# Will this change to a Trainium2 kernel pass its check?

The kernel runs 3 model parts in a row (qformer, siglip, santa) on the 8 cores of one Trainium2 chip. It is written with Tile and Bass and kept as a source tree under src/, which a build step joins into one file. The check builds it, runs it in the instruction-level simulator with the race detector on, and compares the outputs with a reference. The source before the change passes.

## The change

~~~diff
--- a/src/common/norm.py
+++ b/src/common/norm.py
@@ -33,5 +33,6 @@
     kit = s.kit
     if engine == "act":
         return s.op("act", after, kit.act.activation, out, in_, ACT.Identity, bias=stats.nm, scale=stats.rs)
-    return s.op("dve", after, kit.dve.tensor_scalar, out, in_, stats.mv[:, 0:1], stats.rs, ALU.subtract, ALU.mult)
+    call = s.engines[engine].tensor_scalar
+    return s.op(engine, after, call, out, in_, stats.mv[:, 0:1], stats.rs, ALU.subtract, ALU.mult)
 
--- a/src/common/stream.py
+++ b/src/common/stream.py
@@ -35,6 +35,8 @@
     return name, tensor, [(tensor[:, :, :], src.rearrange("(k p) n -> p k n", p=128))]
 def by_blocks(name, tensor, src):
     return name, tensor, [(tensor[:, :, :], src.rearrange("(p k) n -> p k n", p=128))]
+def column(tensor, dst, src):
+    return tensor, dst, src.rearrange("(p k) -> p k", p=128)
 def row(tensor, src, at=0):
     rows, n = tensor.shape[0], src.shape[0]
     src = src.unsqueeze(0)
--- a/src/qformer/config.py
+++ b/src/qformer/config.py
@@ -1,5 +1,6 @@
 DIM = 768
 TILES = DIM // 128
+NEXT = DIM + 384
 HALF = 128
 POSITIONS = 256
 HEAD = 64
--- a/src/qformer/fold.py
+++ b/src/qformer/fold.py
@@ -19,5 +19,8 @@
     first, second = plan.y0[:, CHUNKS[0]], plan.y0[:, CHUNKS[1]]
     stats = plan.stats.view(3, 32)
     root, _ = statistics(s, stats, [first, second, first], eps, [[rows[0]], [rows[1]], []])
-    return normalize(s, "dve", stats, plan.xn0[:, :], plan.y0[:, :], [root])
+    return [
+        normalize(s, "dve", stats, plan.xn0[:, : c.DIM], plan.y0[:, :], [root]),
+        normalize(s, "pool", stats, plan.xn0[:, c.DIM :], first, [root]),
+    ]
 
--- a/src/qformer/layer.py
+++ b/src/qformer/layer.py
@@ -145,8 +145,8 @@
         warm(s, 20, 1)
         done = fold.hand_over(s, plan, after.EPS, rows)
         s.keep(rows, plan.y0)
-        s.keep([done], plan.xn0)
-        s.banks([done], 0, 1, 5, 6)
+        s.keep(done, plan.xn0)
+        s.banks(done, 0, 1, 5, 6)
         s.rest(plan.parts, plan.rows, plan.y0, plan.g_m, plan.b_m, *plan.stats.tensors[:4])
         s.rest(consts.fold, consts.power, consts.zeros)
     stream.batch("w_down b of siglip", gate)
--- a/src/qformer/loads.py
+++ b/src/qformer/loads.py
@@ -1,4 +1,4 @@
-from src.common.stream import by_blocks, by_rows, row
+from src.common.stream import by_blocks, by_rows, column, row
 from src.qformer import config as c
 def early_vectors(kit, plan):
     ins = kit.ins
@@ -32,7 +32,7 @@
     return [(tensor, tensor[:, 0:1], src[0:128].unsqueeze(1)), (tensor, tensor[0:64, 1:2], src[128:192].unsqueeze(1))]
 def columns(ins, tensor, name):
     for i, kind in enumerate("gb"):
-        yield tensor, tensor[:, i, :], ins[f"qformer_{kind}_{name}"].rearrange("(p k) -> p k", p=128)
+        yield column(tensor, tensor[:, i, :], ins[f"qformer_{kind}_{name}"])
 def mix_rows(dst, src):
     grouped = src.rearrange("(g j) n -> j g n", j=c.COLS)
     pairs = src.rearrange("(j h r) n -> h r j n", h=2, r=c.COLS)
--- a/src/qformer/plan.py
+++ b/src/qformer/plan.py
@@ -73,8 +73,8 @@
                 "mixT2": bf(128, c.TILES, c.HALF),
                 "part": bf(128, c.DIM),
                 "parts": bf(128, c.DIM),
-                "xn0": bf(32, c.DIM),
-                "all_xn0": bf(128, 2, c.DIM),
+                "xn0": bf(32, c.NEXT),
+                "all_xn0": bf(128, 2, c.NEXT),
                 "y0": bf(32, c.DIM),
                 "all_y0": bf(128, 2, c.DIM),
             },
--- a/src/santa/attention.py
+++ b/src/santa/attention.py
@@ -3,16 +3,16 @@
 from src.santa import config as c
 LAST = slice(0, c.KEYS - 256)
 NEW = slice(64, 64 + c.BLOCK)
-def past_keys(s, plan, groups, banks, engine):
+def past_keys(s, plan, pairs, banks, engine):
     marks = []
-    for n, number in zip(groups, banks):
-        bank = s.kit.bf16(number)[:, : 3 * c.PAST].rearrange("p (b s) -> p b s", b=3)
-        moves = []
-        for i in range(3):
-            moves += [(bank[:, i, j * 128 : (j + 1) * 128], plan.k[:, 3 * n + i, j, :]) for j in range(2)]
-            moves.append((bank[:, i, 256:320], plan.k[0:64, 3 * n + i, 2, :]))
-        done = flips(s, moves)
-        marks.append(copy(s, engine, plan.kT[:, 3 * n : 3 * n + 3, : c.PAST], bank, [done]))
+    for m, number in zip(pairs, banks):
+        bank = s.kit.bf16(number)[:, : 5 * 128]
+        done = flips(s, [(bank[:, j * 128 : (j + 1) * 128], plan.k[:, m, j, :]) for j in range(5)])
+        for i in range(2):
+            out = plan.kT[:, 2 * m + i, : c.PAST].rearrange("p (n j) -> p j n", j=5)
+            in_ = bank.rearrange("p (j i n) -> p i j n", j=5, i=2)[:, i, :, :]
+            last = copy(s, engine, out, in_, [done])
+        marks.append(last)
     return marks
 def spread(s, plan):
     kit, thin = s.kit, c.THIN
@@ -52,7 +52,7 @@
         done = inverse(s, soft, slice(n, n + 1), [exps[n]], rows)
         shared = share(s, "dve", soft, n, p, [done], rows)
         cols = slice(128 * n, 128 * n + rows.stop)
-        moves = [(turned[:, j, cols], p[:, j * 128 : (j + 1) * 128]) for j in range(2)]
+        moves = [(turned[:, j, cols], p[:, j:256:2]) for j in range(2)]
         flipped = flips(s, [*moves, (turned[LAST, 2, cols], p[:, 256 : c.KEYS])], [shared])
     first = copy(s, "dve", plan.pT[:, 0:2, :], turned[:, 0:2, :], [flipped])
     last = copy(s, "act", plan.pT[LAST, 2, :], turned[LAST, 2, :], [flipped, first])
--- a/src/santa/layer.py
+++ b/src/santa/layer.py
@@ -6,16 +6,18 @@
 def columns(kit, plan, wires, received):
     with section(kit, "santa_project") as s:
         blank = s.op("pool", (), kit.pool.memset, plan.q[:, :, :], 0.0)
-        keys = attention.past_keys(s, plan, (2, 3), (0, 1), "act")
+        columns = s.op("pool", (), kit.pool.tensor_copy, plan.norm[:, :, :], plan.norm16[:, :, :])
+        joined = project.join(s, plan)
+        keys = attention.past_keys(s, plan, (4, 5), (0, 1), "act")
         warm(s, 6, 4)
         project.start(s, plan)
-        arrived = project.arrive(s, plan, received)
-        sent = project.project(s, plan, arrived)
+        arrived = project.arrive(s, plan, received, columns)
+        sent = project.project(s, plan, arrived, joined)
         s.keep([sent], plan.sent)
         s.keep([blank], plan.q)
         s.banks(keys, 0, 1)
         s.banks([sent], 2, 4, 5, 6)
-        s.rest(received, plan.hT, plan.w, plan.b, plan.k, plan.kT, plan.pack.cols)
+        s.rest(received, plan.hT, plan.w, plan.w_kv, plan.b, plan.k, plan.kT, plan.norm, plan.norm16)
         s.rest(kit.consts.eye, kit.consts.ones, kit.consts.zeros)
     wires.post("qkv", [scatter(plan.received[:, :, :], plan.sent[:, :], "R (S b) n -> S b R n")])
 def attend(kit, plan, wires):
--- a/src/santa/loads.py
+++ b/src/santa/loads.py
@@ -1,23 +1,19 @@
-from src.common.stream import by_rows, row
+from src.common.stream import by_rows, column, row
 from src.santa import config as c
 def source(kit, plan):
     ins = kit.ins
-    for name, dst in (("k", plan.k), ("v", plan.v)):
-        past = ins[f"santa_{name}_past"]
-        pairs = past[:, 0, 0:256, :].rearrange("b (p j) e -> p b j e", j=2)
-        rest = past[:, 0, 256:320, :].rearrange("b s e -> s b e")
-        yield f"{name} of santa", dst, [(dst[:, :, 0:2, :], pairs), (dst[0:64, :, 2, :], rest)]
-    parts, at = [], 0
-    for name in ("w_q", "w_k", "w_v"):
-        src = ins["santa_" + name].rearrange("(k p) n -> p k n", p=128)
-        parts.append((plan.w[:, :, at : at + src.shape[2]], src))
-        at += src.shape[2]
-    yield "w_qkv of santa", plan.w, parts
+    k, v = (ins[f"santa_{name}_past"][:, 0, :, :] for name in "kv")
+    yield "k of santa", plan.k, [(plan.k[:, :, :, :], k.rearrange("(m i) (p j) e -> (i p) m j e", i=2, j=5))]
+    pairs, rest = v[:, 0:256, :].rearrange("b (p j) e -> p b j e", j=2), v[:, 256:320, :].rearrange("b s e -> s b e")
+    yield "v of santa", plan.v, [(plan.v[:, :, 0:2, :], pairs), (plan.v[0:64, :, 2, :], rest)]
+    blocks = lambda name: ins["santa_" + name].rearrange("(p k) n -> p k n", p=128)
+    yield "w_kv of santa", plan.w_kv, [(plan.w_kv[:, i, :, :], blocks(name)) for i, name in enumerate(("w_k", "w_v"))]
+    yield "w_q of santa", plan.w, [(plan.w[:, :, 0 : c.COLS], blocks("w_q"))]
     yield by_rows("w_o of santa", plan.w_o, ins["santa_w_o"])
 def late_vectors(kit, plan):
-    ins, pack = kit.ins, plan.pack
-    for name in ("g_a", "b_a"):
-        yield from pack.load_flat(name + " of santa", ins["santa_" + name])
+    ins = kit.ins
+    for i, name in enumerate(("g_a", "b_a")):
+        yield column(plan.norm16, plan.norm16[:, i, :], ins["santa_" + name])
     yield row(plan.b_o, ins["santa_b_o"])
     for name, at in (("b_q", 0), ("b_k", c.COLS), ("b_v", c.COLS + c.THIN)):
         yield row(plan.b, ins["santa_" + name], at=at)
--- a/src/santa/plan.py
+++ b/src/santa/plan.py
@@ -2,12 +2,13 @@
 from src.common.softmax import Soft
 from src.santa import config as c
 class Plan:
-    def __init__(self, kit, vec_at, pack):
+    def __init__(self, kit, vec_at):
         bf = lambda *shape: (list(shape), BF16)
         lay = kit.line_up
         for name, tensor in {
             **lay("a4", {"t_w": bf(128, c.TILES, c.COLS + 2 * c.THIN)}),
-            **lay("a3", {"t_k": bf(128, c.BLOCK, 3, 128), "t_v": bf(128, c.BLOCK, 3, 128)}),
+            **lay("a2", {"w_kv": bf(128, 2, c.TILES, c.THIN)}),
+            **lay("a3", {"t_k": bf(128, 6, 5, 128), "t_v": bf(128, c.BLOCK, 3, 128)}),
             **lay("act", {"t_kT": bf(128, c.BLOCK, c.KEYS), "t_w_o": bf(128, c.TILES, c.COLS)}),
             **lay("kv", {"t_hT": bf(128, c.TILES, c.ROWS), "t_q": bf(128, c.BLOCK, 32), "k_row": bf(c.BLOCK, 128)}),
             **lay("row", {"t_p": bf(128, 2, c.KEYS), "t_pT": bf(128, 3, c.BLOCK * c.HEADS)}),
@@ -20,16 +21,16 @@
                     "t_all_mix": bf(128, 8, c.HEADS * c.BLOCK),
                     "t_y2": bf(c.ROWS, c.COLS),
                 },
-                at=20352,
+                at=21504,
             ),
             **lay("out", {"t_all_y2": bf(c.ROWS, 8, c.COLS)}),
         }.items():
             setattr(self, name.removeprefix("t_"), tensor)
-        self.pack = pack
         rows = {"t_b": bf(1, c.COLS + 2 * c.THIN), "t_b_o": bf(1, c.COLS)}
+        rows |= {"t_norm16": bf(128, 2, c.TILES), "t_norm": ([128, 2, c.TILES], F32)}
         rows |= {"own": bf(2, 32), "far": bf(2, 6, c.BLOCK), "own32": ([2, 32], F32), "far32": ([2, 6, c.BLOCK], F32)}
-        self.b, self.b_o, self.own, self.far, self.own32, self.far32 = lay("vec", rows, vec_at).values()
-        self.soft = Soft(kit, "sa", "vec", vec_at + 1856, 128, 2)
+        self.b, self.b_o, self.norm16, self.norm, self.own, self.far, self.own32, self.far32 = lay("vec", rows, vec_at).values()
+        self.soft = Soft(kit, "sa", "vec", vec_at + 2048, 128, 2)
     def posts(self, before):
         return {
             "y1": [before.all_y1[:, :, :, :]],
--- a/src/santa/project.py
+++ b/src/santa/project.py
@@ -1,25 +1,27 @@
 from src.common.matmul import affine_col, chain, copy, flips
 from src.santa import config as c
-BANKS = (4, 5, 6)
-ORDER = (0, 3, 1, 2, 4, 9, 10, 5, 11, 6, 12, 7, 8, 13, 15, 14)
+PARTS = ((4, "dve", range(0, 5)), (5, "act", range(5, 10)), (6, "dve", range(10, 16)))
+ORDER = (0, 1, 5, 2, 3, 6, 4, 10, 7, 11, 12, 8, 13, 14, 9, 15)
 def start(s, plan):
     out, n = s.kit.f32(2)[: c.ROWS, : c.COLS + 2 * c.THIN], c.ROWS
     s.op("pe", (), s.kit.pe.matmul, out, s.kit.consts.ones[:, :n], plan.b[:, :], start=True, stop=False)
-def arrive(s, plan, received):
-    kit, marks = s.kit, {}
-    spot = lambda t: kit.bf16(BANKS[t // 3])[:, t % 3 * 128 : t % 3 * 128 + c.ROWS]
-    rows = slice(0, c.ROWS)
-    flipped = [
-        flips(s, [(spot(t), received[rows, t * 128 : (t + 1) * 128]) for t in range(3 * n, 3 * n + 3)]) for n in range(3)
-    ]
-    for t in ORDER:
-        once = t % c.ONCE_TILES
-        cols = plan.pack.col("g_a of santa", t), plan.pack.col("b_a of santa", t)
-        engine = ("dve", "act", "dve")[once // 3]
-        marks[t] = affine_col(s, engine, plan.hT[:, t, :], spot(once), *cols, [flipped[once // 3]])
+def join(s, plan):
+    out = plan.w[:, :, c.COLS :].rearrange("p k (i n) -> p i k n", i=2)
+    return s.op("pool", (), s.kit.pool.tensor_copy, out, plan.w_kv[:, :, :, :])
+def arrive(s, plan, received, columns_done):
+    kit, marks, rows = s.kit, {}, slice(0, c.ROWS)
+    done = []
+    for bank, engine, tiles in PARTS:
+        spots = {t: kit.bf16(bank)[:, k * c.ROWS : (k + 1) * c.ROWS] for k, t in enumerate(tiles)}
+        done.append((spots, engine, flips(s, [(spot, received[rows, t :: c.TILES]) for t, spot in spots.items()])))
+    for spots, engine, flipped in done:
+        for t, spot in spots.items():
+            cols = plan.norm[:, 0, t : t + 1], plan.norm[:, 1, t : t + 1]
+            marks[t] = affine_col(s, engine, plan.hT[:, t, :], spot, *cols, [columns_done, flipped])
     return marks
-def project(s, plan, arrived):
+def project(s, plan, arrived, joined):
     out = s.kit.f32(2)[: c.ROWS, : c.COLS + 2 * c.THIN]
-    done = chain(s, out, [(plan.hT[:, t, :], plan.w[:, t, :]) for t in ORDER], start=False, each=[arrived[t] for t in ORDER])
+    pairs = [(plan.hT[:, t, :], plan.w[:, t, :]) for t in ORDER]
+    done = chain(s, out, pairs, [joined], start=False, each=[arrived[t] for t in ORDER])
     return copy(s, "dve", plan.sent[:, :], out, [done])
 
--- a/src/schedule.py
+++ b/src/schedule.py
@@ -26,7 +26,7 @@
         kit.consts = Consts(kit)
         one = QformerPlan(kit)
         two = SiglipPlan(kit, one.end)
-        three = SantaPlan(kit, two.end, two.pack)
+        three = SantaPlan(kit, two.end)
         loads = [*qformer_source(kit, one), *siglip_source(kit, two), *santa_source(kit, three)]
         vectors = [*qformer_vectors(kit, one, two.pack), *siglip_vectors(kit, two), *santa_vectors(kit, three)]
         stream = Stream(kit, between(loads, vectors, "w_co", "w_v of siglip"))
--- a/src/siglip/attention.py
+++ b/src/siglip/attention.py
@@ -3,17 +3,17 @@
 from src.siglip import config as c
 DIMS = slice(0, c.HEAD)
 UNITS = [(h, i) for h in range(c.HEADS) for i in range(2)]
-def arrive(s, plan, received):
-    kit, flipped, marks = s.kit, [], []
-    banks = (0, 5, 6, 7, 3, 4)
-    for t, bank in enumerate(banks):
-        spots = kit.bf16(bank)[:, 0:256]
-        cut = slice(t * 128, (t + 1) * 128)
-        flipped.append(flips(s, [(spots[:, i * 128 : (i + 1) * 128], received[:, i, cut]) for i in range(2)]))
-    for t in range(c.TILES):
-        once, engine = t % c.ONCE_TILES, ("dve", "act")[t % 2]
-        cols = plan.pack.col("g_a", t), plan.pack.col("b_a", t)
-        marks.append(affine_col(s, engine, plan.hT[:, t, :], kit.bf16(banks[once])[:, 0:256], *cols, [flipped[once]]))
+def arrive(s, plan, received, columns_done):
+    kit, columns, marks = s.kit, plan.norm_a, []
+    banks = (0, 5, 0, 5, 6, 7, 6, 7, 3)
+    spots = [kit.bf16(bank)[:, t // 2 % 2 * 256 : t // 2 % 2 * 256 + 256] for t, bank in enumerate(banks)]
+    flipped = []
+    for t, spot in enumerate(spots):
+        flipped.append(flips(s, [(spot[:, i * 128 : (i + 1) * 128], received[:, i, t :: c.TILES]) for i in range(2)]))
+    for t, spot in enumerate(spots):
+        last = max(k for k in range(c.TILES) if banks[k] == banks[t])
+        cols = columns[:, 0, t : t + 1], columns[:, 1, t : t + 1]
+        marks.append(affine_col(s, ("dve", "act")[t % 2], plan.hT[:, t, :], spot, *cols, [columns_done, flipped[last]]))
     return marks
 def project(s, plan, arrived):
     kit, pack = s.kit, plan.pack
@@ -25,7 +25,7 @@
     q_out = [add_col(s, "dve", plan.q[:, h, :], q[:, h * 256 : (h + 1) * 256], pack.col("b_q", h, DIMS), [q_done], c.SCALE) for h in range(2)]
     k_out = []
     for h, engine in enumerate(("act", "dve")):
-        done = chain(s, k[h], pairs(plan.w_k, h), arrived[-2:])
+        done = chain(s, k[h], pairs(plan.w_k, h))
         k_out.append(add_col(s, engine, plan.k[:, h, :], k[h], pack.col("b_k", h, DIMS), [done]))
     rows = lambda i: [(plan.hT[:, t, i * 128 : (i + 1) * 128], plan.w_v[:, t, :]) for t in range(c.TILES)]
     chain(s, v[:, 0 : c.COLS], rows(0))
--- a/src/siglip/config.py
+++ b/src/siglip/config.py
@@ -1,7 +1,6 @@
 DIM = 1152
 TILES = DIM // 128
 ONCE = 768
-ONCE_TILES = ONCE // 128
 HALF = 128
 POSITIONS = 256
 HEAD = 72
@@ -14,12 +13,11 @@
 SCALE = 0.11785113
 EPS = 1e-6
 PACKED = {
-    **dict.fromkeys(("g_a", "b_a", "g_m", "b_m", "b_up of siglip"), 9),
+    **dict.fromkeys(("g_m", "b_m", "b_up of siglip"), 9),
     "b_q": 2,
     "b_k": 2,
     "b_v": 2,
     "b_up": 6,
-    **dict.fromkeys(("g_a of santa", "b_a of santa"), 16),
 }
 def hidden(m):
     return min(128, HIDDEN - m * 128)
--- a/src/siglip/fold.py
+++ b/src/siglip/fold.py
@@ -21,5 +21,8 @@
         seen = s.op("dve", rows, kit.dve.bn_stats, entry, chunk)
     again = s.op("dve", [seen], kit.dve.tensor_copy, st[:, 0:12], st[:, 12:24])
     root = finish_statistics(s, stats, eps, again)
-    return normalize(s, "dve", stats, plan.xn3[:, :], plan.y1[0:16, :], [root])
+    return [
+        normalize(s, "dve", stats, plan.xn3[:, : c.DIM], plan.y1[0:16, :], [root]),
+        normalize(s, "pool", stats, plan.xn3[:, c.DIM :], plan.y1[0:16, :TWICE], [root]),
+    ]
 
--- a/src/siglip/layer.py
+++ b/src/siglip/layer.py
@@ -7,8 +7,9 @@
 from src.siglip import config as c
 def attend(kit, plan, wires, stream, received):
     with section(kit, "siglip_attention") as s:
+        columns = s.op("pool", (), kit.pool.tensor_copy, plan.norm_a[:, :, :], plan.norm_a16[:, :, :])
         warm(s, 14, 0)
-        arrived = attention.arrive(s, plan, received)
+        arrived = attention.arrive(s, plan, received, columns)
         gate = s.gate(arrived[0])
         q_out, k_out, v_done, scored = attention.project(s, plan, arrived)
         turned, exps, mixed = attention.attend(s, plan, scored, v_done)
@@ -21,7 +22,8 @@
         s.banks([evacuated[1]], 3)
         s.banks([exps[3]], 7, 0)
         s.rest(received, plan.hT, plan.w_q, plan.w_k, plan.w_v, plan.q, plan.k, plan.v, plan.p, plan.pT)
-        s.rest(plan.pack.cols, *plan.soft.tensors, kit.consts.eye, kit.consts.zeros, kit.consts.spill)
+        s.rest(plan.norm_a, plan.norm_a16, plan.pack.cols, *plan.soft.tensors)
+        s.rest(kit.consts.eye, kit.consts.zeros, kit.consts.spill)
     stream.batch("w_o of siglip", gate)
     thin = scatter(plan.all_b[:, :], plan.mix_b[:, :, :], "R i S n -> S (R i) n")
     wires.post("mix3", [scatter(plan.all_a[:, :, :], plan.mix_a[:, :, :], "R p S n -> S p R n"), thin])
@@ -52,21 +54,21 @@
         s.rest(all_y0, plan.x, plan.x1, plan.xn, plan.hmT, plan.hid, plan.all_a, plan.all_b, plan.w_o, plan.w_up, plan.w_down)
         s.rest(plan.b_o, plan.b_down, plan.pack.cols, *plan.stats.tensors)
         s.rest(*kit.consts.close, *kit.consts.quarter, kit.consts.zeros, kit.consts.spill)
-    stream.batch("w_qkv of santa", gate)
+    stream.batch("w_q of santa", gate)
     wires.post("parts3", [scatter(plan.parts[:, :], plan.part[:, :], "R (S r) n -> S (R r) n")])
 def hand_over(kit, plan, wires, next_plan):
     with section(kit, "siglip_fold") as s:
-        keys = keys_ahead.past_keys(s, next_plan, (0, 1), (6, 7), "act")
+        keys = keys_ahead.past_keys(s, next_plan, (0, 1, 2, 3), (6, 7, 1, 5), "act")
         rows = fold.rows(s, plan, (3, 4, 2))
         warm(s, 16, 0)
         done = fold.hand_over(s, plan, after.EPS, rows)
         wide = fold.widen(s, plan, rows)
-        s.keep([done], plan.xn3)
+        s.keep(done, plan.xn3)
         s.keep(rows, plan.y1)
         s.keep([wide], plan.y1_wide)
         s.banks(rows, 3, 4, 2)
-        s.banks([done], 0)
-        s.banks(keys, 6, 7)
+        s.banks(done, 0)
+        s.banks(keys, 6, 7, 1, 5)
         s.rest(plan.parts, plan.y1, next_plan.k, next_plan.kT, *plan.stats.tensors[:4])
         s.rest(kit.consts.fold, kit.consts.eye, kit.consts.power, kit.consts.zeros)
     wires.post("xn3", [gather(plan.all_xn3[:, :], plan.xn3[:, :], "R r n -> S (R r) n")])
--- a/src/siglip/loads.py
+++ b/src/siglip/loads.py
@@ -1,9 +1,9 @@
-from src.common.stream import by_rows, row
+from src.common.stream import by_blocks, by_rows, column, row
 from src.siglip import config as c
 def source(kit, plan):
     ins = kit.ins
     for name in ("w_q", "w_k", "w_v"):
-        yield by_rows(f"{name} of siglip", getattr(plan, name), ins["siglip_" + name])
+        yield by_blocks(f"{name} of siglip", getattr(plan, name), ins["siglip_" + name])
     yield by_rows("w_up of siglip", plan.w_up, ins["siglip_w_up"])
     down, full = ins["siglip_w_down"], (c.HIDDEN_TILES - 1) * 128
     part = lambda a, b: (plan.w_down[:, a:b, :], down[a * 128 : b * 128, :].rearrange("(k p) n -> p k n", p=128))
@@ -18,7 +18,9 @@
     ins, pack = kit.ins, plan.pack
     for name in ("b_q", "b_k"):
         yield pack.load(name, ins["siglip_" + name].rearrange("(h d) -> h d", h=c.HEADS))
-    for name in ("b_v", "g_a", "b_a", "g_m", "b_m"):
+    for i, name in enumerate(("g_a", "b_a")):
+        yield column(plan.norm_a16, plan.norm_a16[:, i, :], ins["siglip_" + name])
+    for name in ("b_v", "g_m", "b_m"):
         yield from pack.load_flat(name, ins["siglip_" + name])
     yield from pack.load_flat("b_up of siglip", ins["siglip_b_up"])
     for name in ("b_o", "b_down"):
--- a/src/siglip/plan.py
+++ b/src/siglip/plan.py
@@ -26,16 +26,18 @@
             **lay("kv", {"s_xn": bf(128, c.DIM), "hmT": bf(128, c.TILES, c.HALF), "s_hid": bf(128, c.HIDDEN_TILES, c.HALF)}),
             **lay("row", {"x": bf(128, c.ONCE), "x1": bf(128, c.DIM)}),
             **lay("wire", {"s_mix_a": bf(128, 8, c.HALF), "s_mix_b": bf(c.THIN, 8, c.HALF), "s_all_a": bf(128, 8, c.HALF),
-                           "s_all_b": bf(128, c.HALF), "s_part": bf(128, c.DIM), "s_parts": bf(128, c.DIM)}, at=20352),
-            **lay("wire", {"xn3": bf(16, c.DIM), "all_xn3": bf(128, c.DIM), "x2_cols": bf(128, 256),
+                           "s_all_b": bf(128, c.HALF), "s_part": bf(128, c.DIM), "s_parts": bf(128, c.DIM)}, at=21504),
+            **lay("wire", {"xn3": bf(16, 2048), "all_xn3": bf(128, 2048), "x2_cols": bf(128, 256),
                            "y1_wide": bf(16, 2048), "y1": bf(32, c.DIM)}),
         }.items():
             setattr(self, name.removeprefix("s_"), tensor)
         self.all_y1 = kit.nc.dram_tensor("all_y1", [2, 8, 16, c.DIM], BF16)
         self.pack = Pack(kit, "pack", vec_at, c.PACKED)
         at = vec_at + Pack.size(sum(c.PACKED.values()))
-        self.b_o, self.b_down = lay("vec", {"s_b_o": bf(1, c.DIM), "s_b_down": bf(1, c.DIM)}, at).values()
-        at += 2 * 2 * c.DIM
+        vectors = {"s_b_o": bf(1, c.DIM), "s_b_down": bf(1, c.DIM)}
+        vectors |= {"s_norm_a16": bf(128, 2, c.TILES), "s_norm_a": ([128, 2, c.TILES], F32)}
+        self.b_o, self.b_down, self.norm_a16, self.norm_a = lay("vec", vectors, at).values()
+        at += 2 * 2 * c.DIM + 64 + 96
         self.soft = Soft(kit, "ss", "vec", at, 128, 4)
         self.stats = Stats(kit, "sn", "vec", at + Soft.size(4), 128, 6)
         self.end = at + Soft.size(4) + Stats.size(6)
~~~

## Review

Nothing has been printed yet beyond the change itself. The change moves tiles in the wire, a3 and vec areas, adds pool operations, and reorders keys. Which files make up src/?

~~~text
$ wc -l src/*
    1 src/NAME
  206 src/build.py
   48 src/common/arena.py
   47 src/common/consts.py
   62 src/common/exchange.py
   17 src/common/kit.py
   45 src/common/matmul.py
   20 src/common/mesh.py
   36 src/common/norm.py
   49 src/common/order.py
   23 src/common/softmax.py
   41 src/common/stream.py
   35 src/common/vectors.py
    6 src/main.py
   58 src/qformer/close.py
   15 src/qformer/config.py
   59 src/qformer/cross.py
   22 src/qformer/fold.py
  158 src/qformer/layer.py
   43 src/qformer/loads.py
   27 src/qformer/mlp.py
  108 src/qformer/plan.py
   86 src/qformer/selfattn.py
   34 src/qformer/source.py
   66 src/santa/attention.py
   12 src/santa/close.py
   15 src/santa/config.py
   47 src/santa/layer.py
   23 src/santa/loads.py
   50 src/santa/plan.py
   24 src/santa/project.py
   80 src/schedule.py
   71 src/siglip/attention.py
   40 src/siglip/close.py
   25 src/siglip/config.py
   24 src/siglip/fold.py
   77 src/siglip/layer.py
   25 src/siglip/loads.py
   29 src/siglip/mlp.py
   49 src/siglip/plan.py
 1903 total
~~~

The file list gives arena.py as a common file. How does arena.py place tiles, and what does it enforce when a zone overflows or when two tiles overlap?

~~~text
$ cat -n src/common/arena.py | sed -n '1,48p'
1	from concourse import mybir
2	BF16, F32 = mybir.dt.bfloat16, mybir.dt.float32
3	ZONES = {
4	    "const": 5120,
5	    "vec": 23552,
6	    "act": 21760,
7	    "a0": 22528,
8	    "a1": 22528,
9	    "a2": 26880,
10	    "a3": 18432,
11	    "a4": 9216,
12	    "kv": 7168,
13	    "row": 11264,
14	    "wire": 33792,
15	    "out": 4096,
16	}
17	class Arena:
18	    def __init__(self, nc, slab):
19	        self.nc, self.base, self.at = nc, slab, {}
20	        offset = 0
21	        for name, size in ZONES.items():
22	            self.at[name] = (offset, size)
23	            offset += size
24	        self.size = offset
25	        self.banks = [nc.alloc_psum_tensor(f"bank{i}", [128, 512], F32) for i in range(8)]
26	    @staticmethod
27	    def total():
28	        return sum(ZONES.values())
29	    def place(self, name, zone, at, shape, dtype=BF16):
30	        start, size = self.at[zone]
31	        need = mybir.dt.size(dtype)
32	        for n in shape[1:]:
33	            need *= n
34	        assert at % 32 == 0 and at + need <= size, (name, zone, at, need, size)
35	        return self.nc.alloc_sbuf_tensor_at(name, list(shape), dtype, offset=self.base + start + at)
36	    def line_up(self, zone, items, at=0):
37	        placed = {}
38	        for name, (shape, dtype) in items.items():
39	            placed[name] = self.place(name, zone, at, shape, dtype)
40	            need = mybir.dt.size(dtype)
41	            for n in shape[1:]:
42	                need *= n
43	            at += (need + 31) // 32 * 32
44	        return placed
45	    def f32(self, bank):
46	        return self.banks[bank][:, :]
47	    def bf16(self, bank):
48	        return self.banks[bank][:, :].bitcast(BF16)
~~~

The file list gave order.py as a common file. What do section, s.op, s.keep, s.banks, s.rest and s.gate do, and does any of them accept a list of several completions?

~~~text
$ cat -n src/common/order.py | sed -n '1,49p'
1	from contextlib import contextmanager
2	ENGINES = ("pe", "act", "dve", "pool")
3	RING = 4
4	VECTORS = 3
5	class Lines:
6	    def __init__(self, tc):
7	        names = [*ENGINES, *(f"load{k}" for k in range(RING)), *(f"vec{k}" for k in range(VECTORS))]
8	        self.semaphores = {name: tc.alloc_semaphore(name) for name in names}
9	        self.gate, self.opened = tc.alloc_semaphore("gate"), 0
10	def whole(tensor):
11	    return tensor[tuple(slice(None) for _ in tensor.shape)]
12	class Section:
13	    def __init__(self, kit, lines, done):
14	        self.kit, self.lines, self.done = kit, lines, done
15	        self.count, self.reached = {}, {}
16	        self.engines = {"pe": kit.pe, "act": kit.act, "dve": kit.dve, "pool": kit.pool, "sp": kit.sp}
17	    def mark(self, line, ins, by=1):
18	        ins.then_inc(self.lines[line], by)
19	        self.count[line] = self.count.get(line, 0) + by
20	        return line, self.count[line]
21	    def wait(self, engine, *marks):
22	        for mark in marks:
23	            line, n = mark
24	            if self.reached.get((engine, line), 0) < n:
25	                self.engines[engine].wait_ge(self.lines[line], n)
26	                self.reached[engine, line] = n
27	    def op(self, engine, after, call, *args, **kwargs):
28	        self.wait(engine, *after)
29	        return self.mark(engine, call(*args, **kwargs))
30	    def gate(self, *marks):
31	        self.wait("pool", *marks)
32	        lines = self.kit.lines
33	        self.kit.pool.nop().then_inc(lines.gate, 1)
34	        lines.opened += 1
35	        return lines.opened
36	    def keep(self, marks, *tensors):
37	        for line, n in marks:
38	            self.done.setdefault((self.lines[line], n), []).extend(whole(t) for t in tensors)
39	    def rest(self, *tensors):
40	        self.keep([*self.count.items()], *tensors)
41	    def banks(self, marks, *numbers):
42	        self.keep(marks, *(self.kit.arena.banks[k] for k in numbers))
43	@contextmanager
44	def section(kit, name):
45	    done = {}
46	    with kit.tc.tile_critical(name=name, done=done):
47	        s = Section(kit, kit.lines.semaphores, done)
48	        yield s
49	        s.rest()
~~~

The change widens xn0 and all_xn0 in qformer/plan.py. Which offsets do xn0, all_xn0, y0, all_y0 and the other qformer tiles take in each zone?

~~~text
$ cat -n src/qformer/plan.py | sed -n '1,80p'
1	from src.common.arena import BF16, F32
2	from src.common.norm import Stats
3	from src.common.softmax import Soft
4	from src.qformer import config as c
5	class Plan:
6	    def __init__(self, kit):
7	        bf = lambda *shape: (list(shape), BF16)
8	        lay = kit.line_up
9	        for name, tensor in lay(
10	            "act",
11	            {
12	                "xs": bf(128, 2, c.DIM),
13	                "x": bf(128, c.DIM),
14	                "xqT": bf(128, c.TILES, c.HALF),
15	                "w_q": bf(128, c.TILES, c.COLS),
16	                "w_k": bf(128, c.TILES, c.COLS),
17	                "w_v": bf(128, c.TILES, c.COLS),
18	                "xsT": bf(128, c.TILES, c.POSITIONS),
19	                "q_a": bf(128, c.HALF),
20	                "q_b": bf(64, c.HALF),
21	                "k_a": bf(128, c.POSITIONS),
22	                "k_b": bf(64, c.POSITIONS),
23	                "v": bf(128, 2, c.COLS),
24	                "p": bf(128, c.HEADS, c.POSITIONS),
25	                "pT": bf(128, c.HEADS * 2, c.HALF),
26	            },
27	        ).items():
28	            setattr(self, name, tensor)
29	        wide = {"cp": bf(128, c.HEADS, c.SOURCE), "cpT": bf(128, c.HEADS * 8, c.HALF)}
30	        self.cp, self.cpT = lay("act", wide, at=3 * c.DIM * 2).values()
31	        self.mem = kit.place("mem", "a0", 0, [128, 4, c.SOURCE_DIM])
32	        self.memT = kit.place("memT", "a1", 0, [128, c.SOURCE_TILES, c.OWN])
33	        self.w_ck, self.w_cv, self.w_o, self.w_co = lay(
34	            "a2",
35	            {
36	                "w_ck": bf(128, c.SOURCE_TILES, c.COLS),
37	                "w_cv": bf(128, c.SOURCE_TILES, c.COLS),
38	                "w_o": bf(128, c.TILES, c.DIM),
39	                "w_co": bf(128, c.TILES, c.DIM),
40	            },
41	        ).values()
42	        self.w_up, self.w_down = lay("a3", {"w_up": bf(128, c.TILES, c.HIDDEN), "w_down": bf(128, c.TILES, c.DIM)}).values()
43	        self.ck_a, self.ck_b, self.cv = lay(
44	            "kv", {"ck_a": bf(128, 2, c.OWN), "ck_b": bf(64, 2, c.OWN), "cv": bf(128, 8, c.COLS)}
45	        ).values()
46	        self.w_cq, self.mixT, self.xn, self.x1T, self.x2T, self.hid, self.cq_a, self.cq_b = lay(
47	            "row",
48	            {
49	                "w_cq": bf(128, c.TILES, c.COLS),
50	                "mixT": bf(128, c.TILES, c.HALF),
51	                "xn": bf(128, c.DIM),
52	                "x1T": bf(128, c.TILES, c.HALF),
53	                "x2T": bf(128, c.TILES, c.HALF),
54	                "hid": bf(128, c.TILES, c.HALF),
55	                "cq_a": bf(128, c.HALF),
56	                "cq_b": bf(64, c.HALF),
57	            },
58	        ).values()
59	        (self.rows,) = lay("act", {"rows0": ([32, c.DIM], F32)}, at=12288).values()
60	        self.wire(kit)
61	        self.vectors(kit)
62	    def wire(self, kit):
63	        bf = lambda *shape: (list(shape), BF16)
64	        placed = kit.line_up(
65	            "wire",
66	            {
67	                "mix1_a": bf(128, c.HALF),
68	                "mix1_b": bf(64, c.HALF),
69	                "all1_a": bf(128, 8, c.HALF),
70	                "all1_b": bf(64, 8, c.HALF),
71	                "mix2_a": bf(128, c.HALF),
72	                "mix2_b": bf(64, c.HALF),
73	                "mixT2": bf(128, c.TILES, c.HALF),
74	                "part": bf(128, c.DIM),
75	                "parts": bf(128, c.DIM),
76	                "xn0": bf(32, c.DIM),
77	                "all_xn0": bf(128, 2, c.DIM),
78	                "y0": bf(32, c.DIM),
79	                "all_y0": bf(128, 2, c.DIM),
80	            },
~~~

Where do the siglip tiles lie, and what is in wire?

~~~text
$ cat -n src/siglip/plan.py | sed -n '1,49p'
1	from src.common.arena import BF16, F32
2	from src.common.norm import Stats
3	from src.common.softmax import Soft
4	from src.common.vectors import Pack
5	from src.siglip import config as c
6	class Plan:
7	    def __init__(self, kit, vec_at):
8	        bf = lambda *shape: (list(shape), BF16)
9	        lay = kit.line_up
10	        for name, tensor in {
11	            **lay("a4", {f"w_{n}": bf(128, c.TILES, c.COLS) for n in "qkv"}),
12	            **lay("a2", {"s_w_o": bf(128, c.TILES, c.DIM)}),
13	            **lay("a1", {"s_w_up": bf(128, c.TILES, c.HIDDEN)}),
14	            **lay("a0", {"s_w_down": bf(128, c.HIDDEN_TILES, c.DIM)}),
15	            **lay(
16	                "act",
17	                {
18	                    "hT": bf(128, c.TILES, c.POSITIONS),
19	                    "s_q": bf(c.HEAD, c.HEADS, c.POSITIONS),
20	                    "s_k": bf(c.HEAD, c.HEADS, c.POSITIONS),
21	                    "s_v": bf(128, 2, 3 * c.HEAD),
22	                    "s_p": bf(128, 4, c.POSITIONS),
23	                    "s_pT": bf(128, c.HEADS, 2, c.POSITIONS),
24	                },
25	            ),
26	            **lay("kv", {"s_xn": bf(128, c.DIM), "hmT": bf(128, c.TILES, c.HALF), "s_hid": bf(128, c.HIDDEN_TILES, c.HALF)}),
27	            **lay("row", {"x": bf(128, c.ONCE), "x1": bf(128, c.DIM)}),
28	            **lay("wire", {"s_mix_a": bf(128, 8, c.HALF), "s_mix_b": bf(c.THIN, 8, c.HALF), "s_all_a": bf(128, 8, c.HALF),
29	                           "s_all_b": bf(128, c.HALF), "s_part": bf(128, c.DIM), "s_parts": bf(128, c.DIM)}, at=20352),
30	            **lay("wire", {"xn3": bf(16, c.DIM), "all_xn3": bf(128, c.DIM), "x2_cols": bf(128, 256),
31	                           "y1_wide": bf(16, 2048), "y1": bf(32, c.DIM)}),
32	        }.items():
33	            setattr(self, name.removeprefix("s_"), tensor)
34	        self.all_y1 = kit.nc.dram_tensor("all_y1", [2, 8, 16, c.DIM], BF16)
35	        self.pack = Pack(kit, "pack", vec_at, c.PACKED)
36	        at = vec_at + Pack.size(sum(c.PACKED.values()))
37	        self.b_o, self.b_down = lay("vec", {"s_b_o": bf(1, c.DIM), "s_b_down": bf(1, c.DIM)}, at).values()
38	        at += 2 * 2 * c.DIM
39	        self.soft = Soft(kit, "ss", "vec", at, 128, 4)
40	        self.stats = Stats(kit, "sn", "vec", at + Soft.size(4), 128, 6)
41	        self.end = at + Soft.size(4) + Stats.size(6)
42	    def posts(self, before):
43	        return {
44	            "y0": [before.all_y0[:, :, :]],
45	            "mix3": [self.all_a[:, :, :], self.all_b[:, :]],
46	            "parts3": [self.parts[:, :]],
47	            "xn3": [self.all_xn3[:, :]],
48	            "cols3": [self.x2_cols[:, :]],
49	        }
~~~

The tree list gives stream.py with 41 lines. How are load batches named, gated and issued, and what orders a load with earlier users of its bytes?

~~~text
$ cat -n src/common/stream.py | sed -n '1,41p'
1	from src.common.order import RING, section
2	class Stream:
3	    def __init__(self, kit, loads):
4	        self.kit, self.todo, self.turn = kit, list(loads), 0
5	    def batch(self, until, gate=None):
6	        kit = self.kit
7	        with section(kit, "stream") as s:
8	            if gate is not None:
9	                kit.sp.wait_ge(kit.lines.gate, gate)
10	            name, vectors = None, {}
11	            while name != until:
12	                name, tensor, parts = self.todo.pop(0)
13	                if name.startswith("vec"):
14	                    vectors.setdefault(name, []).extend(t for t, _, _ in parts)
15	                    for _, dst, src in parts:
16	                        s.mark(name, kit.sp.dma_start(dst, src), 16)
17	                    continue
18	                marks = []
19	                for dst, src in parts:
20	                    line = f"load{self.turn % RING}"
21	                    self.turn += 1
22	                    if s.count.get(line):
23	                        s.wait("sp", (line, s.count[line]))
24	                    marks.append(s.mark(line, kit.sp.dma_start(dst, src), 16))
25	                s.keep(marks, tensor)
26	            for line, tensors in vectors.items():
27	                s.keep([(line, s.count[line])], *unique(tensors))
28	def unique(tensors):
29	    return {id(tensor): tensor for tensor in tensors}.values()
30	def small(s, line, queue, loads):
31	    for _, dst, src in loads:
32	        mark = s.mark(line, s.engines[queue].dma_start(dst, src), 16)
33	    s.keep([mark], *unique(tensor for tensor, _, _ in loads))
34	def by_rows(name, tensor, src):
35	    return name, tensor, [(tensor[:, :, :], src.rearrange("(k p) n -> p k n", p=128))]
36	def by_blocks(name, tensor, src):
37	    return name, tensor, [(tensor[:, :, :], src.rearrange("(p k) n -> p k n", p=128))]
38	def row(tensor, src, at=0):
39	    rows, n = tensor.shape[0], src.shape[0]
40	    src = src.unsqueeze(0)
41	    return tensor, tensor[:, at : at + n], src if rows == 1 else src.to_broadcast([rows, n])
~~~

The siglip tile places are read. Which banks, keeps and rests do the siglip sections hold, and where do the gates stand?

~~~text
$ cat -n src/siglip/layer.py | sed -n '1,77p'
1	from src.common.exchange import gather, scatter
2	from src.common.matmul import preload, warm
3	from src.common.order import section
4	from src.santa import attention as keys_ahead
5	from src.santa import config as after
6	from src.siglip import attention, close, fold, mlp
7	from src.siglip import config as c
8	def attend(kit, plan, wires, stream, received):
9	    with section(kit, "siglip_attention") as s:
10	        warm(s, 14, 0)
11	        arrived = attention.arrive(s, plan, received)
12	        gate = s.gate(arrived[0])
13	        q_out, k_out, v_done, scored = attention.project(s, plan, arrived)
14	        turned, exps, mixed = attention.attend(s, plan, scored, v_done)
15	        preload(s, kit.ACT.Gelu_apprx_tanh)
16	        evacuated, copied = attention.send_copies(s, plan, mixed)
17	        s.keep(copied, plan.mix_a, plan.mix_b)
18	        for n, bank in enumerate((1, 2, 5, 6)):
19	            s.banks([turned[n]], bank)
20	        s.banks([evacuated[0]], 4)
21	        s.banks([evacuated[1]], 3)
22	        s.banks([exps[3]], 7, 0)
23	        s.rest(received, plan.hT, plan.w_q, plan.w_k, plan.w_v, plan.q, plan.k, plan.v, plan.p, plan.pT)
24	        s.rest(plan.pack.cols, *plan.soft.tensors, kit.consts.eye, kit.consts.zeros, kit.consts.spill)
25	    stream.batch("w_o of siglip", gate)
26	    thin = scatter(plan.all_b[:, :], plan.mix_b[:, :, :], "R i S n -> S (R i) n")
27	    wires.post("mix3", [scatter(plan.all_a[:, :, :], plan.mix_a[:, :, :], "R p S n -> S p R n"), thin])
28	def feed_forward(kit, plan, wires, stream, all_y0):
29	    with section(kit, "siglip_feed_forward") as s:
30	        rows = (5, 6, 7)
31	        picked = close.pick(s, plan, all_y0)
32	        close.residual(s, plan, rows, picked)
33	        sums, banks = (3, 4, 2), (6, 7, 0, 1, 5)
34	        mlp.start(s, plan, sums)
35	        warm(s, 10, 0)
36	        projected = close.project(s, plan, rows)
37	        gate = s.gate(projected[0])
38	        kept, normed = close.norm(s, plan, rows, (0, 1, 7), projected, lambda: warm(s, 14, 1))
39	        hid = [mlp.up(s, plan, 0, banks[0], each=normed), mlp.up(s, plan, 1, banks[1])]
40	        mlp.residual(s, plan, sums, kept)
41	        for m in range(2, c.HIDDEN_TILES):
42	            hid.append(mlp.up(s, plan, m, banks[m % 5], [hid[m - 5]] if m >= 5 else ()))
43	            mlp.down(s, plan, m - 2, sums, hid[m - 2])
44	        for m in (c.HIDDEN_TILES - 2, c.HIDDEN_TILES - 1):
45	            summed = mlp.down(s, plan, m, sums, hid[m])
46	        preload(s, kit.ACT.Exp)
47	        out = mlp.finish(s, plan, sums, summed)
48	        s.keep(out, plan.part)
49	        for mark, bank in zip(out, sums):
50	            s.banks([mark], bank)
51	        s.banks([hid[-1]], *banks)
52	        s.rest(all_y0, plan.x, plan.x1, plan.xn, plan.hmT, plan.hid, plan.all_a, plan.all_b, plan.w_o, plan.w_up, plan.w_down)
53	        s.rest(plan.b_o, plan.b_down, plan.pack.cols, *plan.stats.tensors)
54	        s.rest(*kit.consts.close, *kit.consts.quarter, kit.consts.zeros, kit.consts.spill)
55	    stream.batch("w_qkv of santa", gate)
56	    wires.post("parts3", [scatter(plan.parts[:, :], plan.part[:, :], "R (S r) n -> S (R r) n")])
57	def hand_over(kit, plan, wires, next_plan):
58	    with section(kit, "siglip_fold") as s:
59	        keys = keys_ahead.past_keys(s, next_plan, (0, 1), (6, 7), "act")
60	        rows = fold.rows(s, plan, (3, 4, 2))
61	        warm(s, 16, 0)
62	        done = fold.hand_over(s, plan, after.EPS, rows)
63	        wide = fold.widen(s, plan, rows)
64	        s.keep([done], plan.xn3)
65	        s.keep(rows, plan.y1)
66	        s.keep([wide], plan.y1_wide)
67	        s.banks(rows, 3, 4, 2)
68	        s.banks([done], 0)
69	        s.banks(keys, 6, 7)
70	        s.rest(plan.parts, plan.y1, next_plan.k, next_plan.kT, *plan.stats.tensors[:4])
71	        s.rest(kit.consts.fold, kit.consts.eye, kit.consts.power, kit.consts.zeros)
72	    wires.post("xn3", [gather(plan.all_xn3[:, :], plan.xn3[:, :], "R r n -> S (R r) n")])
73	    wires.post("cols3", [scatter(plan.x2_cols[:, :], plan.y1_wide[:, :], "R r (S n) -> S (R r) n")])
74	def rows_out(kit, plan, wires):
75	    wires.post("y1", [gather(plan.all_y1[:, :, :, :], plan.y1[:, :], "R (t r) n -> S t R r n", t=2)])
76	def output(kit, plan):
77	    kit.sp.dma_start(kit.outs[1][:, :], plan.all_y1[:, :, :, :].rearrange("t R r n -> (t R r) n"))
~~~

The siglip plan shows hT, q, k and v in zone act. How do the siglip projections use banks 0, 1, 2, 3 and 4, and which engine writes or reads each bank?

~~~text
$ cat -n src/siglip/attention.py | sed -n '1,71p'
1	from src.common.matmul import add_col, affine_col, chain, copy, flips
2	from src.common.softmax import expo, inverse, peak, share
3	from src.siglip import config as c
4	DIMS = slice(0, c.HEAD)
5	UNITS = [(h, i) for h in range(c.HEADS) for i in range(2)]
6	def arrive(s, plan, received):
7	    kit, flipped, marks = s.kit, [], []
8	    banks = (0, 5, 6, 7, 3, 4)
9	    for t, bank in enumerate(banks):
10	        spots = kit.bf16(bank)[:, 0:256]
11	        cut = slice(t * 128, (t + 1) * 128)
12	        flipped.append(flips(s, [(spots[:, i * 128 : (i + 1) * 128], received[:, i, cut]) for i in range(2)]))
13	    for t in range(c.TILES):
14	        once, engine = t % c.ONCE_TILES, ("dve", "act")[t % 2]
15	        cols = plan.pack.col("g_a", t), plan.pack.col("b_a", t)
16	        marks.append(affine_col(s, engine, plan.hT[:, t, :], kit.bf16(banks[once])[:, 0:256], *cols, [flipped[once]]))
17	    return marks
18	def project(s, plan, arrived):
19	    kit, pack = s.kit, plan.pack
20	    head = lambda h: slice(h * c.HEAD, (h + 1) * c.HEAD)
21	    pairs = lambda w, h: [(w[:, t, head(h)], plan.hT[:, t, :]) for t in range(c.TILES)]
22	    q, k, v = kit.f32(1)[DIMS, :], [kit.f32(b)[DIMS, 0:256] for b in (2, 4)], kit.f32(3)
23	    for h in range(c.HEADS):
24	        q_done = chain(s, q[:, h * 256 : (h + 1) * 256], pairs(plan.w_q, h), each=None if h else arrived)
25	    q_out = [add_col(s, "dve", plan.q[:, h, :], q[:, h * 256 : (h + 1) * 256], pack.col("b_q", h, DIMS), [q_done], c.SCALE) for h in range(2)]
26	    k_out = []
27	    for h, engine in enumerate(("act", "dve")):
28	        done = chain(s, k[h], pairs(plan.w_k, h), arrived[-2:])
29	        k_out.append(add_col(s, engine, plan.k[:, h, :], k[h], pack.col("b_k", h, DIMS), [done]))
30	    rows = lambda i: [(plan.hT[:, t, i * 128 : (i + 1) * 128], plan.w_v[:, t, :]) for t in range(c.TILES)]
31	    chain(s, v[:, 0 : c.COLS], rows(0))
32	    scored = score(s, plan, q_out[1], k_out)
33	    v_done = chain(s, v[:, c.COLS : 2 * c.COLS], rows(1))
34	    return q_out, k_out, v_done, scored
35	def score(s, plan, q_out, k_out):
36	    units = []
37	    for (h, i), bank in zip(UNITS, (5, 6, 7, 0)):
38	        out, q = s.kit.f32(bank)[:, 0:256], plan.q[:, h, i * 128 : (i + 1) * 128]
39	        units.append((out, s.op("pe", [q_out, k_out[h]], s.kit.pe.matmul, out, q, plan.k[:, h, :], start=True, stop=True)))
40	    return units
41	def attend(s, plan, scored, v_done):
42	    kit, soft, p = s.kit, plan.soft, plan.p
43	    pad = s.op("pool", (), kit.pool.memset, plan.v[:, :, c.HEAD : 2 * c.HEAD], 0.0)
44	    tops = [peak(s, soft, slice(n, n + 1), out, [mark]) for n, (out, mark) in enumerate(scored)]
45	    exps = [expo(s, soft, n, p[:, n, :], out, [tops[n]]) for n, (out, _) in enumerate(scored)]
46	    heads = plan.v[:, :, :].rearrange("p i (g d) -> p i g d", g=3)[:, :, 0::2, :]
47	    v_out = copy(s, "act", heads, kit.f32(3)[:, : 2 * c.COLS].rearrange("p (i h d) -> p i h d", i=2, h=2), [v_done])
48	    turned = []
49	    for n, (h, i) in enumerate(UNITS):
50	        done = inverse(s, soft, slice(n, n + 1), [exps[n]])
51	        shared = share(s, "dve", soft, n, p[:, n, :], [done])
52	        tiles = kit.bf16((1, 2, 5, 6)[n])[:, 0:256].rearrange("p (k n) -> p k n", k=2)
53	        flipped = flips(s, [(tiles[:, kt, :], p[:, n, kt * 128 : (kt + 1) * 128]) for kt in range(2)], [shared])
54	        turned.append(copy(s, "act" if n % 2 else "dve", plan.pT[:, h, :, i * 128 : (i + 1) * 128], tiles, [flipped]))
55	    wide, thin = kit.f32(4)[:, 0:256], kit.f32(3)[: c.THIN, 0:256]
56	    s.wait("pe", pad, v_out)
57	    pairs = lambda h, cols: [(plan.v[:, kt, cols], plan.pT[:, h, kt, :]) for kt in range(2)]
58	    chain(s, wide, pairs(0, slice(0, 128)), turned[0:2], stop=False)
59	    chain(s, wide, pairs(1, slice(c.HEAD, c.HEAD + 128)), turned[2:4], start=False)
60	    mixed = chain(s, thin, pairs(1, slice(c.HEAD + 128, 3 * c.HEAD)))
61	    return turned, exps, mixed
62	def send_copies(s, plan, mixed):
63	    kit, pack, rows = s.kit, plan.pack, slice(0, c.THIN)
64	    pair = lambda t, n: t[:n, 0:2, :].rearrange("p i n -> p (i n)")
65	    a = add_col(s, "dve", pair(plan.mix_a, 128), kit.f32(4)[:, 0:256], pack.col("b_v", 0), [mixed])
66	    b = add_col(s, "act", pair(plan.mix_b, c.THIN), kit.f32(3)[rows, 0:256], pack.col("b_v", 1, rows), [mixed])
67	    marks = []
68	    for tensor, first, n in ((plan.mix_a, a, 128), (plan.mix_b, b, c.THIN)):
69	        rest = tensor[:, 2:8, :].rearrange("p (c i) n -> p c (i n)", i=2)
70	        marks.append(copy(s, "dve", rest, pair(tensor, n).unsqueeze(1).to_broadcast([n, 3, 256]), [first]))
71	    return (a, b), marks
~~~

How do the santa attention steps read kT, k, v, own and far, and which key order do they assume?

~~~text
$ cat -n src/santa/attention.py | sed -n '1,66p'
1	from src.common.matmul import copy, flips
2	from src.common.softmax import expo, inverse, peak, share
3	from src.santa import config as c
4	LAST = slice(0, c.KEYS - 256)
5	NEW = slice(64, 64 + c.BLOCK)
6	def past_keys(s, plan, groups, banks, engine):
7	    marks = []
8	    for n, number in zip(groups, banks):
9	        bank = s.kit.bf16(number)[:, : 3 * c.PAST].rearrange("p (b s) -> p b s", b=3)
10	        moves = []
11	        for i in range(3):
12	            moves += [(bank[:, i, j * 128 : (j + 1) * 128], plan.k[:, 3 * n + i, j, :]) for j in range(2)]
13	            moves.append((bank[:, i, 256:320], plan.k[0:64, 3 * n + i, 2, :]))
14	        done = flips(s, moves)
15	        marks.append(copy(s, engine, plan.kT[:, 3 * n : 3 * n + 3, : c.PAST], bank, [done]))
16	    return marks
17	def spread(s, plan):
18	    kit, thin = s.kit, c.THIN
19	    part = lambda at: plan.received[:, :, c.COLS + at : c.COLS + at + thin]
20	    row = copy(s, "act", plan.k_row[:, :].rearrange("p (R n) -> p R n", R=8), part(0))
21	    values = part(thin).unsqueeze(1).to_broadcast([c.BLOCK, c.BLOCK, 8, thin])
22	    v_out = copy(s, "pool", plan.v[NEW, :, 2, :].rearrange("p b (R n) -> p b R n", R=8), values)
23	    heads = kit.bf16(3)[:, : c.HEADS * c.BLOCK]
24	    cuts = [(heads[:, g * c.BLOCK : (g + 1) * c.BLOCK], plan.received[:, g // 2, g % 2 * 128 : g % 2 * 128 + 128]) for g in range(16)]
25	    flipped = flips(s, cuts)
26	    turned = kit.bf16(4)[:, : c.BLOCK]
27	    key = flips(s, [(turned, plan.k_row[:, :])], [row])
28	    by_pair = heads.rearrange("p (g m i) -> p i m g", g=c.HEADS, i=2)
29	    for i in range(2):
30	        q_out = copy(s, "dve", plan.q[:, i::2, 16 * i : 16 * i + 16], by_pair[:, i, :, :], [flipped], scale=c.SCALE)
31	    k_out = copy(s, "dve", plan.kT[:, :, c.PAST :], turned.unsqueeze(1).to_broadcast([128, c.BLOCK, c.BLOCK]), [key])
32	    return q_out, k_out, v_out
33	def scores(s, plan, spread_marks):
34	    kit, marks = s.kit, []
35	    for m in range(6):
36	        quad = slice(m % 4 * 32, m % 4 * 32 + 32)
37	        out = kit.f32((5, 6)[m // 4])[quad, : c.KEYS]
38	        s.wait("pe", *spread_marks)
39	        kit.pe.matmul(out, plan.q[:, 2 * m, :], plan.kT[:, 2 * m, :], start=True, stop=False)
40	        kit.pe.matmul(out, plan.q[:, 2 * m + 1, :], plan.kT[:, 2 * m + 1, :], start=False, stop=False)
41	        marks.append(s.op("pe", (), kit.pe.matmul, out[:, c.PAST :], plan.own[:, :], plan.far[:, m, :], start=False, stop=True))
42	    return marks[3], marks[5]
43	def attend(s, plan, scored, values):
44	    kit, soft = s.kit, plan.soft
45	    turned = kit.bf16(7)[:, : 3 * 192].rearrange("p (j n) -> p j n", j=3)
46	    parts = ((0, slice(0, 128)), (1, slice(0, 64)))
47	    at = [kit.f32((5, 6)[n])[rows, : c.KEYS] for n, rows in parts]
48	    tops = [peak(s, soft, slice(n, n + 1), at[n], [scored[n]], rows) for n, rows in parts]
49	    exps = [expo(s, soft, n, plan.p[rows, n, :], at[n], [tops[n]], rows=rows) for n, rows in parts]
50	    for n, rows in parts:
51	        p = plan.p[rows, n, :]
52	        done = inverse(s, soft, slice(n, n + 1), [exps[n]], rows)
53	        shared = share(s, "dve", soft, n, p, [done], rows)
54	        cols = slice(128 * n, 128 * n + rows.stop)
55	        moves = [(turned[:, j, cols], p[:, j * 128 : (j + 1) * 128]) for j in range(2)]
56	        flipped = flips(s, [*moves, (turned[LAST, 2, cols], p[:, 256 : c.KEYS])], [shared])
57	    first = copy(s, "dve", plan.pT[:, 0:2, :], turned[:, 0:2, :], [flipped])
58	    last = copy(s, "act", plan.pT[LAST, 2, :], turned[LAST, 2, :], [flipped, first])
59	    out = kit.f32(0)[:, : 12 * 16]
60	    s.wait("pe", last, values)
61	    for b in range(c.BLOCK):
62	        cols = slice(16 * b, 16 * b + 16)
63	        for j, rows in ((0, slice(0, 128)), (1, slice(0, 128)), (2, LAST)):
64	            ins = kit.pe.matmul(out[:, cols], plan.v[rows, b, j, :], plan.pT[rows, j, cols], start=j == 0, stop=j == 2)
65	    mixed = s.mark("pe", ins)
66	    return exps, last, copy(s, "dve", plan.mix[:, :], out, [mixed])
~~~

In qformer/fold.py and siglip/fold.py, normalize is called twice now with two engines. What does statistics in norm.py return, which tensors does it hold, and are stats.mv and stats.rs both covered by the root mark?

~~~text
$ cat -n src/common/norm.py | sed -n '1,36p'
1	from concourse import mybir
2	from src.common.arena import F32
3	ALU = mybir.AluOpType
4	ACT = mybir.ActivationFunctionType
5	class Stats:
6	    def __init__(self, kit, name, zone, at, rows, chunks):
7	        f32 = lambda n: ([rows, n], F32)
8	        sizes = (("st", 6 * chunks), ("mv", 2), ("ve", 1), ("rs", 1), ("nm", 1))
9	        self.tensors = list(kit.line_up(zone, {f"{name}_{k}": f32(n) for k, n in sizes}, at).values())
10	    @staticmethod
11	    def size(chunks):
12	        return (24 * chunks + 31) // 32 * 32 + 128
13	    def view(self, chunks, rows):
14	        st, mv, ve, rs, nm = self.tensors
15	        return View(st[:rows, : 6 * chunks], mv[:rows, :], ve[:rows, :], rs[:rows, :], nm[:rows, :])
16	class View:
17	    def __init__(self, st, mv, ve, rs, nm):
18	        self.st, self.mv, self.ve, self.rs, self.nm = st, mv, ve, rs, nm
19	def statistics(s, stats, chunks, eps, after):
20	    seen = [
21	        s.op("dve", after[i], s.kit.dve.bn_stats, stats.st[:, 6 * i : 6 * i + 6], chunk) for i, chunk in enumerate(chunks)
22	    ]
23	    return finish_statistics(s, stats, eps, seen[-1]), seen
24	def finish_statistics(s, stats, eps, seen):
25	    kit, rows = s.kit, stats.rs.shape[0]
26	    seen = s.op("dve", [seen], kit.dve.bn_aggr, stats.mv, stats.st)
27	    seen = s.op("dve", [seen], kit.dve.tensor_scalar, stats.ve, stats.mv[:, 1:2], eps, None, ALU.add)
28	    root = s.op("pool", [seen], kit.pool.tensor_tensor, stats.rs, stats.ve, kit.consts.power[:rows, :], ALU.pow)
29	    return root
30	def shift(s, stats, root):
31	    return s.op("dve", [root], s.kit.dve.scalar_tensor_tensor, stats.nm, stats.mv[:, 0:1], -1.0, stats.rs, ALU.mult, ALU.mult)
32	def normalize(s, engine, stats, out, in_, after):
33	    kit = s.kit
34	    if engine == "act":
35	        return s.op("act", after, kit.act.activation, out, in_, ACT.Identity, bias=stats.nm, scale=stats.rs)
36	    return s.op("dve", after, kit.dve.tensor_scalar, out, in_, stats.mv[:, 0:1], stats.rs, ALU.subtract, ALU.mult)
~~~

The section helper relies on tile_critical. What do the docs state about tile_critical, done= and where the waits of a section are placed?

~~~text
$ grep -rnE 'done=|done`|tile_critical' docs
(library or docs, not printed)
~~~

The grep pointed to docs/trainium-docs/programming-models/02-tile.md lines 118 to 160: in the body of a section Tile does not order the instructions against each other. What do these lines say about waits at entry, left-out tensors, and several keys per tensor?

~~~text
$ cat -n docs/trainium-docs/programming-models/02-tile.md | sed -n '118,172p'
(library or docs, not printed)
~~~

For sections with done=, the Tile page states that tensors which alloc_sbuf_tensor_at placed on shared bytes under different names are ordered at section edges, that a tile listed under several keys is finished once all are reached, and that a body access waits for earlier work on its tensors. The qformer tiles in wire end at 21248, below 21504. Neither the grouping rule for (i p) nor a byte limit for a send was shown, so both stay open. Does the check confirm that the offsets, waits and key order worked out from the lines hold?

## Verdict

1. The change makes the fold send widened rows, takes weights by blocks, moves gains out of the pack, and reorders past keys.
2. Wire: all_y0 ends at 21248, below 21504; y1 ends at 15104, below y0 at 16640. It shares bytes with all_xn0, whose reads siglip_attention rests.
3. w_kv shares a2 with w_o of siglip, which siglip_feed_forward rests; by the Tile page the load waits for that section. Its gate opens inside the section, so no cycle was found.
4. Siglip arrive waits for the last flip of each bank; the first q chain waits for all nine marks, which covers the k chains and the scores. Santa arrive waits for its bank's flips and columns_done; the projection also waits for joined.
5. The pool normalize waits for root, which follows the dve statistics and the rows; both marks are kept.
6. Keys: partition 64i+p, slot j is key 5p+j, and kT is written at 5n+j, natural order; p[:, j:256:2] matches the value pairs 2p+j. Strided tiles t::9 and t::16 match by_blocks and column.
7. Open: rearrange merging (i p), whose strides fit if the past length is 320, and send size limits. Both likely hold. The heaviest risk, the w_kv overlap, comes out ordered.

Forecast: passes.

## The check

~~~text
tile_stack_qformer_siglip_santa.py: 38 modules, 1751 lines
Relative error of output 0 in the simulator: 4.840e-03
Relative error of output 1 in the simulator: 5.900e-03
Relative error of output 2 in the simulator: 6.648e-03
1 passed
~~~

## What the pass rests on

The check printed 1 passed, with the largest relative error 6.648e-03, so the verdict held. The wait on joined is the one order between the pool copy into plan.w and the projection that no other mark in the changed lines repeats. Does the check fail once that wait is gone?

In src/santa/project.py, join has pool copy w_kv into the last 32 columns of plan.w, and the projection has pe read plan.w. Both stand in the section santa_project, and Tile adds no waits between the instructions of its body. The list [joined] makes pe wait for the third pool mark, after the memset of q and the copy of norm. The marks in arrived cover the second pool mark at most. Without joined, nothing orders the pool write before the pe read, so the race detector should report them.

~~~diff
--- a/src/santa/project.py
+++ b/src/santa/project.py
@@ -22,6 +22,6 @@
 def project(s, plan, arrived, joined):
     out = s.kit.f32(2)[: c.ROWS, : c.COLS + 2 * c.THIN]
     pairs = [(plan.hT[:, t, :], plan.w[:, t, :]) for t in ORDER]
-    done = chain(s, out, pairs, [joined], start=False, each=[arrived[t] for t in ORDER])
+    done = chain(s, out, pairs, start=False, each=[arrived[t] for t in ORDER])
     return copy(s, "dve", plan.sent[:, :], out, [done])
 
~~~

Data race: the race detector raises a RaceCondition on the bytes of t_w between the pool tensor_copy in join and a pe matmul of the projection in santa_project.

~~~text
tile_stack_qformer_siglip_santa.py: 38 modules, 1751 lines
E   concourse.bass_interp.WorkerRaceCondition: Worker process crashed during simulation: 1 (exit code 1), 2 (exit code 1), 4 (exit code 1), 5 (exit code 1), 7 (exit code 1)
E   Worker 1 raised bass_rust.RaceCondition: Single-core race (core 0)
E   READ(timed_kernel/t_w_220) without proper synchronization with prior op WRITE(timed_kernel/t_w_220) which is Pool instruction #36, but this READ is only synchronized with Pool instructions through #35.
E   Prior Instruction I-3494 :  PL TensorCopy wait:S[load0]>=176 out=[dt.bfloat16@timed_kernel/t_w_220_set+256:[[4608, 128], [16, 2], [288, 16], [1, 16]]] in=[dt.bfloat16@timed_kernel/w_kv_221_set:[[512, 128], [1, 512]]]  update:S[pool]++1 layer=timed_kernel
E   Current Instruction I-3556 :  PE Matmult wait:S[load1]>=176 out=[dt.float32@bank2_set:[[512, 96], [1, 288]]] in=[dt.bfloat16@timed_kernel/t_w_220_set:[[4608, 128], [1, 288]], dt.bfloat16@timed_kernel/t_hT_226_set:[[1536, 128], [1, 96]]] start_tensor_calc=False stop_tensor_calc=False tile_size=(128, 128) tile_position=(0, 0)  layer=timed_kernel
E   Prior WRITE AP: PhysicalAccessPattern(ap=[[4608, 128], [16, 2], [288, 16], [1, 16]], offset=256, dtype=dt.bfloat16, dynamic_ap_info=None, memref='timed_kernel/t_w_220', memsetref='timed_kernel/t_w_220_set', shape_register=None, bass_ap=None)
E   Current READ AP: PhysicalAccessPattern(ap=[[4608, 128], [1, 288]], offset=0, dtype=dt.bfloat16, dynamic_ap_info=None, memref='timed_kernel/t_w_220', memsetref='timed_kernel/t_w_220_set', shape_register=None, bass_ap=None)
E   Shadow view of prior WRITE:1358
E   Shadow view of current READ:1421
E   Prior Instruction Traceback:
E     File "test_sim_stack_qformer_siglip_santa.py", line 1161, in test_tile_stack_qformer_siglip_santa
E       _rtest()
E     File "test_sim_stack_qformer_siglip_santa.py", line 867, in test_tile_stack_qformer_siglip_santa
E       _ret = tile_stack_qformer_siglip_santa_kernel(tc, ins, outs)
E     File "src/main.py:6, in tile_stack_qformer_siglip_santa_kernel
E       schedule__run(tc, ins, outs)
E     File "src/schedule.py:52, in schedule__run
E       santa_layer__columns(kit, three, wires, two.all_xn3)
E     File "src/santa/layer.py:10, in santa_layer__columns
E       joined = santa_project__join(s, plan)
E     File "src/santa/project.py:10, in santa_project__join
E       return s.op("pool", (), s.kit.pool.tensor_copy, out, plan.w_kv[:, :, :, :])
E     File "src/common/order.py:29, in op
E       return self.mark(engine, call(*args, **kwargs))
E   Current Instruction Traceback:
E     File "test_sim_stack_qformer_siglip_santa.py", line 1161, in test_tile_stack_qformer_siglip_santa
E       _rtest()
E     File "test_sim_stack_qformer_siglip_santa.py", line 867, in test_tile_stack_qformer_siglip_santa
E       _ret = tile_stack_qformer_siglip_santa_kernel(tc, ins, outs)
E     File "src/main.py:6, in tile_stack_qformer_siglip_santa_kernel
E       schedule__run(tc, ins, outs)
E     File "src/schedule.py:52, in schedule__run
E       santa_layer__columns(kit, three, wires, two.all_xn3)
E     File "src/santa/layer.py:15, in santa_layer__columns
E       sent = santa_project__project(s, plan, arrived, joined)
E     File "src/santa/project.py:25, in santa_project__project
E       done = common_matmul__chain(s, out, pairs, start=False, each=[arrived[t] for t in santa_project__ORDER])
E     File "src/common/matmul.py:10, in common_matmul__chain
E       ins = s.kit.pe.matmul(out, lhs_t, rhs, start=start and i == 0, stop=stop and i == last)
E   caused by RuntimeError: in instruction I-3556: OpDebugInfo(OpDebugInfoData { op_name: None, tensorizer_id: None, filename: Some("tile_stack_qformer_siglip_santa.py"), lineno: Some(678), bass_funcname: Some("common_matmul__chain"), kernel_name: Some("test_tile_stack_qformer_siglip_santa:timed_kernel"), 
E   (The other workers' errors are in this exception's `raised`, and on stderr.)
1 failed
~~~

## Why

In src/santa/project.py, join has pool copy w_kv into the last columns of plan.w (t_w), and the projection has pe read that tile in the same section, santa_project. The mark joined, a count on the semaphore pool, makes pe wait for that copy. The changed kernel passed with it; with only that wait removed, worker 1 raised RaceCondition: the matmul's read of t_w was synchronized with pool through instruction #35, while the TensorCopy was #36. The runs do not isolate the other parts, such as the wire offset 21504, the flipped[last] waits in src/siglip/attention.py or the new key order. In these runs, where pool copied into a tile that pe read in the same section, the order held with pe waiting for the copy's mark and raced when no wait reached that copy.

Read before the verdict: src/common/arena.py:1-48, src/common/order.py:1-49, src/qformer/plan.py:1-80, src/siglip/plan.py:1-49, src/common/stream.py:1-41, src/siglip/layer.py:1-77, src/siglip/attention.py:1-71, src/santa/attention.py:1-66, src/common/norm.py:1-36, docs/trainium-docs/programming-models/02-tile.md:118-172.
